# Will this change to a Trainium2 kernel pass its check?

The kernel runs 3 model parts in a row (siglip, confl, internlm) on the 8 cores of one Trainium2 chip. It is written with Tile and Bass and kept as a source tree under src/, which a build step joins into one file. The check builds it, runs it in the instruction-level simulator with the race detector on, and compares the outputs with a reference. The source before the change passes.

## The change

~~~diff
--- a/src/common/plan.py
+++ b/src/common/plan.py
@@ -44,12 +44,12 @@
     yield chain(86272, 94464, ("normS", BF, 128, 4, 288), ("normL", BF, 128, 8, 256))
     yield chain(94880, 128480, ("sw_qkv", BF, 128, 3, 9, 144), ("sw_o", BF, 128, 2, 1152), ("sw_up", BF, 128, 9, 538), ("sw_down", BF, 128, 5, 1152))
     yield chain(94464, 102656, ("v0", BF, 128, 32, 128))
-    yield chain(102656, 110848, ("iw_o", BF, 128, 2, 2048))
+    yield chain(102656, 110848, ("v1", BF, 128, 32, 128))
     yield chain(112096, 128480, ("v2", BF, 128, 32, 128), ("v3", BF, 128, 32, 128))
     yield chain(128480, 175584, ("cw_f1up", BF, 128, 8, 512), ("cw_f1down", BF, 128, 4, 1024), ("cw_qkv", BF, 128, 3, 8, 128), ("cw_o", BF, 128, 1, 1024),
                 ("cw_pw1", BF, 128, 2, 8, 128), ("cw_pw2", BF, 128, 1, 1024), ("cw_f2up", BF, 128, 8, 512), ("cw_f2down", BF, 128, 4, 1024))
     yield chain(128480, 144864, ("iw_qkv", BF, 128, 16, 512))
-    yield chain(144864, 153056, ("v1", BF, 128, 32, 128))
+    yield chain(144864, 153056, ("iw_o", BF, 128, 2, 2048))
     yield chain(175584, SLAB, ("kTc", BF, 128, 128, 128))
     yield chain(191968, 208352, ("rowT", BF, 1, 2048), ("sg_qkv", BF, 128, 3, 9, 144))
 def tables():
--- a/src/internlm/plan.py
+++ b/src/internlm/plan.py
@@ -1,8 +1,8 @@
-KEYS = 43
-W = KEYS + 7
-WO = W + 6
-KEY = (*range(KEYS, KEYS + 7), W + 7)
-VALS = (KEYS - 1, W + 9, W + 8, W + 10)
+FIRST = 43
+KEY = (*range(FIRST, FIRST + 5), FIRST + 14, FIRST + 15, FIRST + 16)
+W = FIRST + 8
+VALS = (FIRST + 5, FIRST + 6, FIRST + 7, FIRST + 17)
+WO = FIRST + 18
 KB, VB = 16, 32
 def vectors(vec, row, ins):
     for t in range(2):
--- a/src/prologue.py
+++ b/src/prologue.py
@@ -1,4 +1,5 @@
 from src.common import consts, vectors
+from src.common.exchange import ARRIVE
 from src.confl import plan as cplan
 from src.internlm import plan as iplan
 from src.siglip import entry, qkv
@@ -27,20 +28,27 @@
     nc.tensor.wait_ge(s.col_act, 1)
     vectors.columns(nc, a, vs, a["rowS"], ps, loaded, s.vec_pe, slice(18, None))
 def later(nc, a, s, stream, ins):
-    nc.sync.wait_ge(s.v_pe, 4)
+    wait = lambda sem, n: nc.sync.wait_ge(sem, ARRIVE * n)
+    wait(s.gat[0], 1)
+    iplan.keys(nc, a, stream, ins, range(2))
+    wait(s.sct[0][1], 2)
+    nc.sync.wait_ge(s.vec_pe, 3)
+    iplan.keys(nc, a, stream, ins, range(2, 5))
+    wait(s.sct[1][1], 2)
     iplan.values(nc, a, stream, ins, 0)
-    iplan.keys(nc, a, stream, ins, range(2))
-    nc.sync.wait_ge(s.vec_pe, 3)
-    nc.sync.wait_ge(s.up_pe, 1)
-    iplan.keys(nc, a, stream, ins, range(2, 7))
-    nc.sync.wait_ge(s.gat[1], 48)
+    wait(s.sct[0][1], 3)
+    iplan.values(nc, a, stream, ins, 1)
+    wait(s.sct[1][1], 3)
+    iplan.values(nc, a, stream, ins, 2)
+    wait(s.gat[1], 3)
     iplan.weights(nc, a, stream, ins)
+    iplan.keys(nc, a, stream, ins, range(5, 7))
+    wait(s.sct[1][1], 4)
+    iplan.keys(nc, a, stream, ins, range(7, 8))
+    wait(s.gat[1], 4)
+    iplan.values(nc, a, stream, ins, 3)
+    wait(s.gat[1], 6)
     iplan.last(nc, a, stream, ins)
-    iplan.keys(nc, a, stream, ins, range(7, 8))
-    iplan.values(nc, a, stream, ins, 2)
-    nc.sync.wait_ge(s.dn_pe, 40)
-    nc.sync.wait_ge(s.conv, 16)
-    iplan.values(nc, a, stream, ins, 1)
 def columns(nc, a, s, vt, vc):
     vectors.columns(nc, a, vt, a["rowT"], a.f32(4, vt.w), (s.vec_in3, 16 * len(vt.loads)), s.vec_pe)
     vectors.keep(nc, a.f32(4, vt.w), a["taps"][:, :], (s.vec_pe, 3), s.vec_dve)
--- a/src/schedule.py
+++ b/src/schedule.py
@@ -116,8 +116,7 @@
         send()
     key(7)
     warm(nc, a, 16, 0)
-def tail(nc, a, s, stream, ins, full):
-    iplan.values(nc, a, stream, ins, 3)
+def tail(nc, a, s, full):
     outputs.send(nc, s, full[2], a["y1_1"][:, :], 0, s.yout1)
     table(nc, a, ACT.Exp, 5)
     iqkv.project(nc, a, s, 6)
@@ -148,7 +147,7 @@
         prologue.first(nc, a, s, stream, ins, vs, vc, vt)
         prologue.later(nc, a, s, stream, ins)
         blocks(nc, a, s, stream, vs, vc, vt, full)
-        tail(nc, a, s, stream, ins, full)
+        tail(nc, a, s, full)
         mix.values(nc, a, s, stream)
         mix.project(nc, a, s, stream)
         mix.collect(nc, a, s)
--- a/src/siglip/plan.py
+++ b/src/siglip/plan.py
@@ -1,5 +1,5 @@
 from src.siglip.config import DH
-X0, X1, X2, X3, WQ, WK, WV, WO, UP, DOWN, DOWN_T, BO, BD, GM, BM = range(15)
+X0, X1, X2, X3, WQ, WK, WV, UP, DOWN, DOWN_T, WO, BO, BD, GM, BM = range(15)
 def vectors(vec, ins):
     g = lambda n: ins[f"siglip_{n}"]
     for n in ("b_a", "g_a"):
@@ -20,11 +20,11 @@
 def load_rest(nc, a, s, stream, ins):
     g = lambda n: ins[f"siglip_{n}"]
     put = lambda i, out, in_: stream.load(nc.sync, i, out, in_)
-    nc.sync.wait_ge(s.zero, 1)
-    put(WO, a["sw_o"][0:DH, :, :], g("w_o").rearrange("(h p) n -> p h n", p=DH))
     put(UP, a["sw_up"][:, :, :], rows(g("w_up"), 9))
     put(DOWN, a["sw_down"][:, 0:4, :], rows(g("w_down")[0:512, :], 4))
     put(DOWN_T, a["sw_down"][0:26, 4, :], g("w_down")[512:538, :])
+    nc.sync.wait_ge(s.zero, 1)
+    put(WO, a["sw_o"][0:DH, :, :], g("w_o").rearrange("(h p) n -> p h n", p=DH))
     for i, n in ((BO, "b_o"), (BD, "b_down"), (GM, "g_m"), (BM, "b_m")):
         put(i, a["brow"][:, i - BO, :], g(n).rearrange("(g w) -> g w", g=4))
 
~~~

## Review

The change moves iw_o and v1 in src/common/plan.py, renumbers stream indices in two plan files, and replaces the waits in later of src/prologue.py. Which tiles share the bytes around 86272 to 153056 in the slab plan, and how does chain place them?

~~~text
$ cat -n src/common/plan.py | sed -n '1,80p'
1	from concourse import mybir
2	BF, F = mybir.dt.bfloat16, mybir.dt.float32
3	SLAB = 208896
4	def chain(o, end, *items):
5	    out = {}
6	    for name, dtype, *shape in items:
7	        n = 4 if dtype == F else 2
8	        for s in shape[1:]:
9	            n *= s
10	        out[name] = (o, shape, dtype)
11	        o += -(-n // 32) * 32
12	    assert o <= end, (items[0][0], o, end)
13	    return out
14	def constants():
15	    yield chain(0, 2176, ("ident", BF, 128, 128), ("sel", BF, 128, 2, 32), ("gsum", F, 128, 128), ("selg", BF, 4, 128),
16	                ("perm", BF, 128, 128), ("fold", F, 128, 32), ("ident32", F, 128, 128), ("junk", F, 128, 8), ("ones", F, 128, 1))
17	    yield chain(2176, 11072, ("biasA", BF, 128, 9), ("gainA", F, 128, 9), ("colC", BF, 128, 96), ("vecS", F, 128, 64),
18	                ("vecC", F, 128, 96), ("taps", F, 128, 17), ("brow", BF, 4, 8, 288), ("qkvb", F, 128, 6), ("biasL", BF, 128, 4, 256))
19	def owner():
20	    both = lambda name, dtype, n: ((name + "0", dtype, 128, n), (name + "1", dtype, 128, n))
21	    yield chain(11072, 22528, ("xown", F, 128, 2, 288), *both("xn", BF, 288), *both("tmp", F, 288), ("normO", BF, 128, 2, 256),
22	                *both("hsend", BF, 288), ("st", F, 128, 2, 6), ("mv", F, 128, 2, 2), ("tot", F, 128, 2, 4), ("nw", F, 128, 2, 2, 4),
23	                *both("y0_", BF, 288), *both("y1_", BF, 256), ("y2", BF, 128, 256))
24	def exchange():
25	    both = lambda name, *shape: ((name + "0", BF, *shape), (name + "1", BF, *shape))
26	    yield chain(22528, 55296, *both("hall", 128, 8, 288), *both("part", 128, 2, 1152), *both("recv", 128, 2, 1152), *both("hid", 128, 5, 256))
27	    yield chain(22528, 50176, ("h1", BF, 128, 9, 512), ("xnat", BF, 128, 4, 1152), ("xn1_0", BF, 128, 1152), ("xn1_1", BF, 128, 1152),
28	                ("st1", F, 128, 4, 3, 6), ("mv1", F, 128, 4, 2), ("nx1", F, 128, 2, 2), ("nw1", F, 128, 2, 2, 2), ("x64", BF, 64, 1152))
29	    yield chain(50176, 55296, ("y2all", BF, 128, 8, 256))
30	def scratch():
31	    yield chain(55296, 67776, ("qT", BF, 128, 2, 512), ("kT", BF, 128, 2, 512), ("V", BF, 128, 4, 144), ("P", BF, 128, 3, 512),
32	                ("PT", BF, 128, 2, 512), ("mixT", BF, 128, 2, 512), ("sm", F, 128, 4, 4))
33	    yield chain(55296, 67776, ("rowS", BF, 1, 5632))
34	    yield chain(67776, 86272, ("cs", BF, 128, 2, 4, 32), ("cexp", BF, 128, 8, 128), ("cosT", BF, 128, 512), ("sinT", BF, 128, 512),
35	                ("swap", BF, 128, 128), ("diag", BF, 128, 15, 128), ("uT", BF, 128, 526), ("qraw", BF, 128, 512), ("kraw", BF, 128, 512),
36	                ("vraw", BF, 128, 2, 256), ("rt", F, 128, 2, 256), ("sig", F, 128, 2, 256), ("cst", F, 128, 4, 6), ("cmv", F, 128, 4, 2),
37	                ("csq", F, 128, 2, 4), ("ctot", F, 128, 2, 4), ("cstall", F, 128, 8, 8), ("cn", BF, 128, 4, 128))
38	    yield chain(68288, 70336, ("inverse", BF, 128, 3, 128))
39	    yield chain(77536, 86272, ("rowL", BF, 4, 10, 256))
40	    yield chain(67776, 86272, ("it1", F, 128, 256), ("it2", F, 128, 128), ("rot", F, 128, 128), ("prod", F, 128, 256), ("vT", BF, 128, 128),
41	                ("vN", BF, 128, 128), ("qI", BF, 128, 128, 2), ("sT", F, 128, 256), ("im", F, 128, 4), ("isum", F, 128, 8),
42	                ("iP", F, 128, 2, 128), ("iPb", BF, 128, 2, 128), ("idiag", BF, 128, 2, 128), ("iPT", BF, 128, 128, 2), ("mixI", BF, 128, 256))
43	def weights():
44	    yield chain(86272, 94464, ("normS", BF, 128, 4, 288), ("normL", BF, 128, 8, 256))
45	    yield chain(94880, 128480, ("sw_qkv", BF, 128, 3, 9, 144), ("sw_o", BF, 128, 2, 1152), ("sw_up", BF, 128, 9, 538), ("sw_down", BF, 128, 5, 1152))
46	    yield chain(94464, 102656, ("v0", BF, 128, 32, 128))
47	    yield chain(102656, 110848, ("iw_o", BF, 128, 2, 2048))
48	    yield chain(112096, 128480, ("v2", BF, 128, 32, 128), ("v3", BF, 128, 32, 128))
49	    yield chain(128480, 175584, ("cw_f1up", BF, 128, 8, 512), ("cw_f1down", BF, 128, 4, 1024), ("cw_qkv", BF, 128, 3, 8, 128), ("cw_o", BF, 128, 1, 1024),
50	                ("cw_pw1", BF, 128, 2, 8, 128), ("cw_pw2", BF, 128, 1, 1024), ("cw_f2up", BF, 128, 8, 512), ("cw_f2down", BF, 128, 4, 1024))
51	    yield chain(128480, 144864, ("iw_qkv", BF, 128, 16, 512))
52	    yield chain(144864, 153056, ("v1", BF, 128, 32, 128))
53	    yield chain(175584, SLAB, ("kTc", BF, 128, 128, 128))
54	    yield chain(191968, 208352, ("rowT", BF, 1, 2048), ("sg_qkv", BF, 128, 3, 9, 144))
55	def tables():
56	    for part in (constants, owner, exchange, scratch, weights):
57	        yield from part()
~~~

Chain packs in 32-byte steps: v1 now covers 102656 to 110848, where sw_o and the start of sw_up lie, and iw_o covers 144864 to 153056, where cw_qkv and cw_o lie. Hazards: overwritten SigLIP or conformer weights, kTc over rowT and sg_qkv, counts and indices. What stands around later in prologue.py?

~~~text
$ cat -n src/prologue.py | sed -n '1,60p'
1	from src.common import consts, vectors
2	from src.confl import plan as cplan
3	from src.internlm import plan as iplan
4	from src.siglip import entry, qkv
5	from src.siglip import plan as splan
6	def first(nc, a, s, stream, ins, vs, vc, vt):
7	    splan.vectors(vs, ins)
8	    vectors.load(nc.scalar, vs, a["rowS"], s.vec_in)
9	    splan.load(nc, a, stream, ins)
10	    consts.make(nc, a, s)
11	    nc.sync.wait_ge(*stream.at(splan.WV))
12	    splan.load_rest(nc, a, s, stream, ins)
13	    pid = nc.sync.partition_id()
14	    cplan.load(nc, a, stream, ins, pid)
15	    cplan.vectors(vc, vt, ins, pid)
16	    iplan.vectors(vc, vt, ins)
17	    vectors.load(nc.sync, vt, a["rowT"], s.vec_in3)
18	    vectors.load_columns(nc.sync, vc, a["colC"], s.vec_in2)
19	    nc.tensor.wait_ge(s.con_dve, 1)
20	    ps, loaded = a.f32(7, vs.w), (s.vec_in, 16 * len(vs.loads))
21	    vectors.columns(nc, a, vs, a["rowS"], ps, loaded, s.vec_pe, slice(0, 18))
22	    nc.scalar.wait_ge(s.vec_pe, 1)
23	    nc.scalar.copy(a["biasA"][:, :], ps[:, 0:9])
24	    nc.scalar.copy(a["gainA"][:, :], ps[:, 9:18]).then_inc(s.col_act, 1)
25	    qkv.clear(nc, a, s)
26	    entry.residual_load(nc, a, s, ins, nc.gpsimd.partition_id())
27	    nc.tensor.wait_ge(s.col_act, 1)
28	    vectors.columns(nc, a, vs, a["rowS"], ps, loaded, s.vec_pe, slice(18, None))
29	def later(nc, a, s, stream, ins):
30	    nc.sync.wait_ge(s.v_pe, 4)
31	    iplan.values(nc, a, stream, ins, 0)
32	    iplan.keys(nc, a, stream, ins, range(2))
33	    nc.sync.wait_ge(s.vec_pe, 3)
34	    nc.sync.wait_ge(s.up_pe, 1)
35	    iplan.keys(nc, a, stream, ins, range(2, 7))
36	    nc.sync.wait_ge(s.gat[1], 48)
37	    iplan.weights(nc, a, stream, ins)
38	    iplan.last(nc, a, stream, ins)
39	    iplan.keys(nc, a, stream, ins, range(7, 8))
40	    iplan.values(nc, a, stream, ins, 2)
41	    nc.sync.wait_ge(s.dn_pe, 40)
42	    nc.sync.wait_ge(s.conv, 16)
43	    iplan.values(nc, a, stream, ins, 1)
44	def columns(nc, a, s, vt, vc):
45	    vectors.columns(nc, a, vt, a["rowT"], a.f32(4, vt.w), (s.vec_in3, 16 * len(vt.loads)), s.vec_pe)
46	    vectors.keep(nc, a.f32(4, vt.w), a["taps"][:, :], (s.vec_pe, 3), s.vec_dve)
47	    vectors.keep(nc, a["colC"][:, 0 : vc.w], a["vecC"][:, 0 : vc.w], (s.vec_in2, 16 * len(vc.loads)), s.vec_dve)
48	    for eng in (nc.scalar, nc.vector):
49	        eng.wait_ge(s.vec_dve, 3)
~~~

The slab plan gave the overlaps of v1 and iw_o; the second open matter is the numbering of the stream indices. What do keys, values, weights and last in src/internlm/plan.py load, and by which index?

~~~text
$ cat -n src/internlm/plan.py | sed -n '1,60p'
1	KEYS = 43
2	W = KEYS + 7
3	WO = W + 6
4	KEY = (*range(KEYS, KEYS + 7), W + 7)
5	VALS = (KEYS - 1, W + 9, W + 8, W + 10)
6	KB, VB = 16, 32
7	def vectors(vec, row, ins):
8	    for t in range(2):
9	        vec.add(f"ilm_g{t}", ins["internlm_g_a"][1024 * t : 1024 * t + 1024], 8)
10	    for n in ("cos", "sin"):
11	        row.add(n, ins[f"internlm_{n}"][0, :], starts=(0, 64))
12	def keys(nc, a, stream, ins, chunks):
13	    src = ins["internlm_k_past"].rearrange("b k s e -> s (b k) e")
14	    for c in chunks:
15	        stream.load(nc.sync, KEY[c], a["kTc"][:, KB * c : KB * c + KB, :], src[:, KB * c : KB * c + KB, :])
16	def values(nc, a, stream, ins, c):
17	    src = ins["internlm_v_past"].rearrange("b k s e -> s (b k) e")
18	    stream.load(nc.sync, VALS[c], a[f"v{c}"][:, :, :], src[:, VB * c : VB * c + VB, :])
19	def weights(nc, a, stream, ins):
20	    lo, i = 0, W
21	    for n in ("w_q", "w_k", "w_v"):
22	        w = ins[f"internlm_{n}"]
23	        for t in range(2):
24	            out = a["iw_qkv"][:, 8 * t : 8 * t + 8, lo : lo + w.shape[1]]
25	            stream.load(nc.sync, i, out, w[1024 * t : 1024 * t + 1024, :].rearrange("(p c) n -> p c n", c=8))
26	            i += 1
27	        lo += w.shape[1]
28	def last(nc, a, stream, ins):
29	    stream.load(nc.sync, WO, a["iw_o"][:, :, :], ins["internlm_w_o"].rearrange("(g p) n -> p g n", p=128))
~~~

The third open matter is the order of engines and who reads the tiles. In which order does src/schedule.py issue the work?

~~~text
$ cat -n src/schedule.py | sed -n '1,80p'
1	from concourse import mybir
2	from src import prologue
3	from src.common import outputs, own, plan, vectors
4	from src.common.arena import Arena
5	from src.common.sems import Sems
6	from src.common.stream import Stream
7	from src.common.warm import table, warm
8	from src.confl import attn, chain, conv, ff, tables
9	from src.confl import plan as cplan
10	from src.confl import qkv as cqkv
11	from src.internlm import keys, mix, scores, spread
12	from src.internlm import plan as iplan
13	from src.internlm import qkv as iqkv
14	from src.siglip import attn as sattn
15	from src.siglip import chain as schain
16	from src.siglip import ff as sff
17	from src.siglip import start
18	ACT = mybir.ActivationFunctionType
19	BF = mybir.dt.bfloat16
20	def blocks(nc, a, s, stream, vs, vc, vt, full):
21	    S, C = (lambda n: a["vecS"][:, vs.col[n] :]), (lambda n: a["vecC"][:, vc.col[n] :])
22	    C1 = lambda n: C(n)[:, 0:1]
23	    key = lambda c: keys.chunk(nc, a, s, stream, c, (4, 7))
24	    got = lambda h, k, factor: chain.collect(nc, a, s, h, k, factor)
25	    take = lambda h: chain.handover(nc, a, s, h, 1, 288)
26	    go = lambda h, k, n: chain.settle(nc, a, s, h, k, n)
27	    out = lambda h, k: own.launch(nc, a, s, h, k, 256)
28	    def finish():
29	        vectors.keep(nc, a.f32(7, vs.w), a["vecS"][:, 0 : vs.w], (s.vec_pe, 2), s.vec_dve)
30	        for eng in (nc.scalar, nc.vector, nc.tensor):
31	            eng.wait_ge(s.vec_dve, 1)
32	    start.run(nc, a, s, stream, S("b_q"), finish)
33	    sattn.run(nc, a, s, stream)
34	    table(nc, a, ACT.Gelu_apprx_tanh, 0)
35	    schain.collect(nc, a, s, 0)
36	    schain.settle(nc, a, s, 0)
37	    own.launch(nc, a, s, 0, 0, 288)
38	    nc.tensor.wait_ge(s.at_x, 4)
39	    tables.norms(nc, a, s, stream)
40	    nc.vector.wait_ge(s.tab_act, 11)
41	    nc.tensor.wait_ge(s.tab_act, 11)
42	    prologue.columns(nc, a, s, vt, vc)
43	    schain.collect(nc, a, s, 1)
44	    up_bias = a["vecS"][:, vs.col["b_up"] : vs.col["b_up"] + 4], S("b_up_t")
45	    sff.up(nc, a, s, stream, 0, up_bias, {0: lambda: schain.settle(nc, a, s, 1), 1: lambda: own.launch(nc, a, s, 1, 0, 288)})
46	    tables.expand(nc, a, s, stream, a["taps"])
47	    cqkv.clear(nc, a, s)
48	    sff.down(nc, a, s, stream, 0, {})
49	    sff.up(nc, a, s, stream, 1, up_bias, {3: lambda: take(0), 4: lambda: go(0, 1, 0)})
50	    sff.down(nc, a, s, stream, 1, {1: lambda: out(0, 1)})
51	    table(nc, a, ACT.Silu, 1)
52	    tables.turn(nc, a, s)
53	    up1 = lambda h, hooks: ff.up(nc, a, s, stream, h, "f1", 10 + 4 * h, 2, C("b_f1up"), cplan.F1UP, hooks)
54	    down1 = lambda h, hooks: ff.down(nc, a, s, stream, h, "f1", 10 + 4 * h, (24 + 4 * h, 18 + 4 * h, 6), cplan.F1DOWN, hooks)
55	    up1(0, {2: lambda: take(1), 3: lambda: go(1, 1, 0)})
56	    down1(0, {0: lambda: out(1, 1)})
57	    nc.tensor.wait_ge(s.tab_dve, 3)
58	    key(0)
59	    up1(1, {1: lambda: got(0, 2, 0.5), 2: lambda: go(0, 2, 1), 3: lambda: own.launch(nc, a, s, 0, 2, 256, False)})
60	    down1(1, {})
61	    cqkv.project(nc, a, s, stream, 0, 3, (26, 6), C1, {1: lambda: got(1, 2, 0.5), 2: lambda: go(1, 2, 1)})
62	    out(1, 2)
63	    cqkv.rotate(nc, a, s, 0)
64	    cqkv.project(nc, a, s, stream, 1, 3, (26, 6), C1)
65	    table(nc, a, ACT.Exp, 2)
66	    cqkv.rotate(nc, a, s, 1)
67	    for h in range(2):
68	        outputs.send(nc, s, full[0], a[f"y0_{h}"][:, :], h, s.yout0)
69	    attn.run(nc, a, s, stream, 8, 4, (32, 26, 6))
70	    table(nc, a, ACT.Sigmoid, 3)
71	    for h in range(2):
72	        got(h, 3, 1.0)
73	        go(h, 3, 2)
74	        out(h, 3)
75	    key(1)
76	    nc.tensor.wait_ge(s.dn_act, 30)
77	    nc.tensor.wait_ge(s.dn_dve, 10)
78	    conv.glu(nc, a, s, stream, 0, 4, C1)
79	    key(2)
80	    conv.glu(nc, a, s, stream, 1, 4, C1)
~~~

The order of work also depends on the later part of the schedule. What do tail and the body in src/schedule.py issue from line 80 on?

~~~text
$ cat -n src/schedule.py | sed -n '80,159p'
80	    conv.glu(nc, a, s, stream, 1, 4, C1)
81	    table(nc, a, ACT.Silu, 4)
82	    nc.tensor.wait_ge(s.kt_act, 6)
83	    conv.taps(nc, a, s)
84	    iqkv.angles(nc, a)
85	    for c in (3, 4):
86	        keys.chunk(nc, a, s, stream, c, (2, 3))
87	    conv.norm(nc, a, s, C1)
88	    nc.tensor.wait_ge(s.kt_act, 10)
89	    for j, h in enumerate((1, 0)):
90	        conv.project(nc, a, s, stream, h, (40 + 4 * j, 30 + 2 * j, 10 + 2 * j), {})
91	    nc.tensor.wait_ge(s.cv_dve, 4)
92	    for h in (1, 0):
93	        got(h, 4, 1.0)
94	        go(h, 4, 3)
95	        out(h, 4)
96	        key(6 - h)
97	    up2 = lambda j, h, hooks: ff.up(nc, a, s, stream, h, "f2", 18 + 4 * j, 5, C("b_f2up"), cplan.F2UP, hooks)
98	    down2 = lambda j, h, hooks, later=None: ff.down(nc, a, s, stream, h, "f2", 18 + 4 * j, (48 + 4 * j, 34 + 4 * j, 14), cplan.F2DOWN, hooks, later)
99	    for t in range(2):
100	        iqkv.fold(nc, a, s, stream, C(f"ilm_g{t}"), t)
101	    up2(0, 1, {})
102	    down2(0, 1, {})
103	    up2(1, 0, {3: lambda: got(1, 5, 0.5)})
104	    def last_norm():
105	        own.average(nc, a, s, 1, 5)
106	        chain.final(nc, a, s, 1, 5)
107	        spread.square(nc, a, s)
108	    def last_spread():
109	        spread.average(nc, a, s, 11)
110	        spread.normalize(nc, a, s)
111	    rest = []
112	    down2(1, 0, {0: last_norm, 2: last_spread}, rest)
113	    spread.launch(nc, a, s)
114	    nc.gpsimd.wait_ge(s.gat[1], 96)
115	    for send in rest:
116	        send()
117	    key(7)
118	    warm(nc, a, 16, 0)
119	def tail(nc, a, s, stream, ins, full):
120	    iplan.values(nc, a, stream, ins, 3)
121	    outputs.send(nc, s, full[2], a["y1_1"][:, :], 0, s.yout1)
122	    table(nc, a, ACT.Exp, 5)
123	    iqkv.project(nc, a, s, 6)
124	    iqkv.rotate(nc, a, s)
125	    scores.cached(nc, a, s, lambda: own.total(nc, a, s, 0, 5, 256))
126	    scores.softmax(nc, a, s, lambda: own.update(nc, a, s, 0, 5, 256, 0.5))
127	    nc.sync.wait_ge(s.yout0, 16 * 8)
128	    nc.sync.wait_ge(s.il_pe, 8)
129	    nc.sync.nop().then_inc(s.fin, 1)
130	    nc.scalar.wait_ge(s.yout1, 16 * 4)
131	    nc.scalar.nop().then_inc(s.fin1, 1)
132	    own.average(nc, a, s, 0, 5)
133	    chain.final(nc, a, s, 0, 5)
134	    nc.gpsimd.wait_ge(s.y_dve, 4)
135	    outputs.send(nc, s, full[1], a["y1_0"][:, :], 0, s.yout2)
136	def run(tc, ins, outs):
137	    nc = tc.nc
138	    ins = {n: t[(slice(None),) * len(t.shape)] for n, t in ins.items()}
139	    a = Arena(nc, plan.SLAB)
140	    for table in plan.tables():
141	        a.place(table)
142	    s, stream = Sems(tc), Stream(tc)
143	    vs, vc, vt = vectors.Vectors(), vectors.Columns(), vectors.Vectors()
144	    rows = (outs[0], outs[1][0:256, :], outs[1][256:512, :])
145	    full = [nc.dram_tensor(f"full{i}", list(o.shape), BF) for i, o in enumerate(rows)]
146	    done = {(s.fin, 1): [full[0][:, :]], (s.fin1, 1): [full[2][:, :]], (s.fin3, 1): [full[1][:, :]], (s.fin2, 1): a.listed(None, range(8))}
147	    with tc.tile_critical(name="layers", done=done):
148	        prologue.first(nc, a, s, stream, ins, vs, vc, vt)
149	        prologue.later(nc, a, s, stream, ins)
150	        blocks(nc, a, s, stream, vs, vc, vt, full)
151	        tail(nc, a, s, stream, ins, full)
152	        mix.values(nc, a, s, stream)
153	        mix.project(nc, a, s, stream)
154	        mix.collect(nc, a, s)
155	        outputs.send_blocks(nc, s, a["y2all"][:, :, :], a["y2"][:, :], s.last)
156	        nc.scalar.wait_ge(s.yout2, 16 * 4)
157	        nc.scalar.nop().then_inc(s.fin3, 1)
158	        nc.gpsimd.wait_ge(s.sent, 16 * (1 + 24 + 12 + 16 + 4 + 1))
159	        nc.gpsimd.wait_ge(s.last, 16)
~~~

The new waits use gat and sct with a factor ARRIVE. Where are gat, sct and ARRIVE set, incremented, waited on and cleared over the whole of src?

~~~text
$ grep -rnE 'ARRIVE|\bgat\b|\bsct\b' src
src/prologue.py:36:    nc.sync.wait_ge(s.gat[1], 48)
src/schedule.py:114:    nc.gpsimd.wait_ge(s.gat[1], 96)
src/internlm/mix.py:2:from src.common.exchange import ARRIVE
src/internlm/mix.py:34:    sem, rounds = ((s.sct[1][0], 7), (s.sct[1][1], 7), (s.conv, 2), (s.free, 2))[n]
src/internlm/mix.py:35:    return sem, ARRIVE * rounds
src/internlm/spread.py:29:    exchange.gather(nc, s, a["hall1"][:, :, 0:256], a["hsend1"][:, 0:256], s.gat[1])
src/internlm/qkv.py:3:from src.common.exchange import ARRIVE
src/internlm/qkv.py:25:    t.wait_ge(s.gat[1], ARRIVE * arrived)
src/common/mlp.py:3:from src.common.exchange import ARRIVE
src/common/mlp.py:7:    t.wait_ge(s.gat[h], ARRIVE * arrived)
src/common/mlp.py:48:    exchange.scatter(nc, s, a[f"recv{h}"][:, u : u + 1, 0:D], a[f"part{h}"][:, u : u + 1, 0:D], s.sct[h][u])
src/common/own.py:3:from src.common.exchange import ARRIVE
src/common/own.py:11:        t.wait_ge(s.sct[h][u], ARRIVE * (k + 1))
src/common/own.py:52:    exchange.gather(nc, s, a[f"hall{h}"][:, :, 0:W], a[f"hsend{h}"][:, 0:W], s.gat[h])
src/common/own.py:54:        nc.gpsimd.wait_ge(s.gat[h], ARRIVE * (k + 1))
src/common/exchange.py:1:ARRIVE = 16
src/common/exchange.py:8:    assert i.ins.remote_sem_inc() == ARRIVE, i.ins.remote_sem_inc()
src/common/sems.py:18:        self.gat, self.sct = (self.gat0, self.gat1), ((self.sct00, self.sct01), (self.sct10, self.sct11))
src/confl/conv.py:3:from src.common.exchange import ARRIVE
src/confl/conv.py:14:    t.wait_ge(s.gat[h], ARRIVE * arrived)
src/confl/conv.py:45:    v.wait_ge(s.conv, ARRIVE)
src/confl/qkv.py:3:from src.common.exchange import ARRIVE
src/confl/qkv.py:12:    t.wait_ge(s.gat[h], ARRIVE * arrived)
src/siglip/attn.py:15:    nc.gpsimd.wait_ge(s.free, exchange.ARRIVE)
~~~

The grep printed ARRIVE = 16 and the gat and sct increments through exchange.gather and exchange.scatter. The index order is now the question: how does Stream map an index to a semaphore and a count, and does it demand consecutive order?

~~~text
$ cat -n src/common/stream.py | sed -n '1,60p'
1	RING = 16
2	class Stream:
3	    def __init__(self, tc):
4	        self.ring = [tc.alloc_semaphore(f"load{i}") for i in range(RING)]
5	    def at(self, i):
6	        return self.ring[i % RING], 16 * (i // RING + 1)
7	    def load(self, eng, i, out, in_):
8	        if i >= RING:
9	            eng.wait_ge(self.ring[i % RING], 16 * (i // RING))
10	        eng.dma_start(out=out, in_=in_).then_inc(self.ring[i % RING], 16)
~~~

Stream uses 16 semaphores; load i waits for 16*(i//16) on ring i mod 16, so a gap in the numbers would stall a later load. New numbers begin at 43, old VALS[0] was 42. Does src/confl/plan.py load 42, or is it left empty?

~~~text
$ cat -n src/confl/plan.py | sed -n '1,60p'
1	from concourse import bass
2	from src.confl.config import TAPS
3	(F1UP, F1DOWN, WQ, WK, WV, WO, COS, SIN, B_F1, B_O, PW1U, PW1G, PW2, B_PW2, F2UP, F2DOWN, B_F2, NORMS) = range(15, 33)
4	ROW = {"b_f1down": (B_F1, 4), "b_o": (B_O, 5), "b_pw2": (B_PW2, 6), "b_f2down": (B_F2, 7)}
5	NORM = ("f1", "a", "c", "f2", "out")
6	def vectors(vec, row, ins, pid):
7	    g = lambda n: ins[f"confl_{n}"]
8	    for n in ("b_f1up", "b_f2up"):
9	        vec.add(n, g(n), 4)
10	    for n in ("b_q", "b_k", "b_v", "g_dw", "b_dw"):
11	        vec.add(n, g(n))
12	    for i, n in enumerate(("b_u", "b_gate")):
13	        vec.add(n, g("b_pw1")[bass.ds(pid * 128 + 1024 * i, 128)])
14	    row.add("taps", g("taps").rearrange("j c -> (j c)"), 1, TAPS)
15	def rows(w, k):
16	    return w.rearrange("(p c) n -> p c n", c=k)
17	def load(nc, a, stream, ins, pid):
18	    g = lambda n: ins[f"confl_{n}"]
19	    put = lambda i, out, in_: stream.load(nc.sync, i, out, in_)
20	    row = lambda n: put(ROW[n][0], a["brow"][:, ROW[n][1], 0:256], g(n).rearrange("(g w) -> g w", g=4))
21	    put(F1UP, a["cw_f1up"][:, :, :], rows(g("w_f1up"), 8))
22	    put(F1DOWN, a["cw_f1down"][:, :, :], rows(g("w_f1down"), 4))
23	    for i, n in enumerate("qkv"):
24	        put(WQ + i, a["cw_qkv"][:, i, :, :], rows(g(f"w_{n}"), 8))
25	    put(WO, a["cw_o"][:, :, :], rows(g("w_o"), 1))
26	    for i, n in enumerate(("cos", "sin")):
27	        put(COS + i, a["cs"][:, i, :, :], g(n).rearrange("(p t) e -> p t e", t=4))
28	    row("b_f1down")
29	    row("b_o")
30	    for i in range(2):
31	        put(PW1U + i, a["cw_pw1"][:, i, :, :], rows(g("w_pw1"), 8)[:, :, bass.ds(pid * 128 + 1024 * i, 128)])
32	    put(PW2, a["cw_pw2"][:, :, :], rows(g("w_pw2"), 1))
33	    row("b_pw2")
34	    put(F2UP, a["cw_f2up"][:, :, :], rows(g("w_f2up"), 8))
35	    put(F2DOWN, a["cw_f2down"][:, :, :], rows(g("w_f2down"), 4))
36	    row("b_f2down")
37	    for i, n in enumerate(NORM):
38	        for j in range(2):
39	            put(NORMS + 2 * i + j, a["rowL"][:, 2 * i + j, :], g(("g_", "b_")[j] + n).rearrange("(g w) -> g w", g=4))
~~~

The conformer plan has names 15 to 32 and ten norm rows from NORMS = 32, so it ends at 41 and does not load 42. By the printed numbers KEY[6] becomes 43 + 15 = 58, on ring 10, which needs 48. The list of stream loads still has to be complete, because ring 10 decides whether load 58 can start. Which lines of the whole of src start a DMA, touch the ring, or load through a stream?

~~~text
$ grep -rnE 'dma_start|\.ring|stream\.load|alloc_semaphore|clear|RING|\bload\(' src
src/prologue.py:8:    vectors.load(nc.scalar, vs, a["rowS"], s.vec_in)
src/prologue.py:9:    splan.load(nc, a, stream, ins)
src/prologue.py:14:    cplan.load(nc, a, stream, ins, pid)
src/prologue.py:17:    vectors.load(nc.sync, vt, a["rowT"], s.vec_in3)
src/prologue.py:25:    qkv.clear(nc, a, s)
src/schedule.py:47:    cqkv.clear(nc, a, s)
src/schedule.py:163:    nc.sync.dma_start(out=outs[2][:, :], in_=a["y2all"][:, :, :].rearrange("p q w -> p (q w)"))
src/internlm/plan.py:15:        stream.load(nc.sync, KEY[c], a["kTc"][:, KB * c : KB * c + KB, :], src[:, KB * c : KB * c + KB, :])
src/internlm/plan.py:18:    stream.load(nc.sync, VALS[c], a[f"v{c}"][:, :, :], src[:, VB * c : VB * c + VB, :])
src/internlm/plan.py:25:            stream.load(nc.sync, i, out, w[1024 * t : 1024 * t + 1024, :].rearrange("(p c) n -> p c n", c=8))
src/internlm/plan.py:29:    stream.load(nc.sync, WO, a["iw_o"][:, :, :], ins["internlm_w_o"].rearrange("(g p) n -> p g n", p=128))
src/common/outputs.py:12:    eng.dma_start(out=view(out), in_=view(full))
src/common/stream.py:1:RING = 16
src/common/stream.py:4:        self.ring = [tc.alloc_semaphore(f"load{i}") for i in range(RING)]
src/common/stream.py:6:        return self.ring[i % RING], 16 * (i // RING + 1)
src/common/stream.py:7:    def load(self, eng, i, out, in_):
src/common/stream.py:8:        if i >= RING:
src/common/stream.py:9:            eng.wait_ge(self.ring[i % RING], 16 * (i // RING))
src/common/stream.py:10:        eng.dma_start(out=out, in_=in_).then_inc(self.ring[i % RING], 16)
src/common/vectors.py:23:        eng.dma_start(out=tile[:, lo : lo + k], in_=ap.rearrange("(p k) -> p k", k=k)).then_inc(sem, 16)
src/common/vectors.py:24:def load(eng, vec, row, sem):
src/common/vectors.py:26:        eng.dma_start(out=row[:, lo : lo + n], in_=ap.rearrange("(r n) -> r n", r=1)).then_inc(sem, 16)
src/common/sems.py:13:            setattr(self, n, tc.alloc_semaphore(n))
src/common/sems.py:15:            setattr(self, n, [tc.alloc_semaphore(f"{n}{h}") for h in range(2)])
src/common/sems.py:17:            setattr(self, n, tc.alloc_semaphore(n, fresh=True))
src/confl/plan.py:17:def load(nc, a, stream, ins, pid):
src/confl/plan.py:19:    put = lambda i, out, in_: stream.load(nc.sync, i, out, in_)
src/confl/qkv.py:37:def clear(nc, a, s):
src/build.py:76:        return load(module).resolve(there, f"{path_of(self.name)}:{line}")
src/build.py:88:            home, new = load(self.modules[n.value.id]).resolve(n.attr, at)
src/build.py:158:def load(name):
src/build.py:164:            load(m)
src/build.py:169:    load("src.main")
src/siglip/plan.py:13:def load(nc, a, stream, ins):
src/siglip/plan.py:17:        stream.load(nc.sync, X0 + t, a["xnat"][:, t, :], x[:, t, :])
src/siglip/plan.py:19:        stream.load(nc.sync, WQ + i, a["sw_qkv"][:, i, :, :], rows(g(n), 9))
src/siglip/plan.py:22:    put = lambda i, out, in_: stream.load(nc.sync, i, out, in_)
src/siglip/qkv.py:7:def clear(nc, a, s):
src/siglip/entry.py:43:        nc.gpsimd.dma_start(out=a["x64"][16 * t : 16 * t + 16, :], in_=ins["siglip_x"][bass.ds(pid * 16 + 128 * t, 16), :]).then_inc(s.res_in, 16)
~~~

No other stream load appeared, so 42 has no loader in the changed source. The race hazards remain: when do mlp.down and its sends follow the last read of SigLIP weights?

~~~text
$ cat -n src/common/mlp.py | sed -n '1,60p'
1	from concourse import mybir
2	from src.common import exchange, tokens
3	from src.common.exchange import ARRIVE
4	ACT = mybir.ActivationFunctionType
5	def up(nc, a, s, h, n, K, w, sizes, func, bias, arrived, loaded, hooks):
6	    t, hall, hid = nc.tensor, a[f"hall{h}"], a[f"hid{h}"]
7	    t.wait_ge(s.gat[h], ARRIVE * arrived)
8	    t.wait_ge(*loaded)
9	    for m, rows in enumerate(sizes):
10	        ps = a.f32((n + m) % 2, 256)
11	        if n + m > 1:
12	            t.wait_ge(s.up_act, n + m - 1)
13	        for c in range(K):
14	            i = t.matmul(ps[0:rows, :], w(c, m), tokens.half(hall, c), start=c == 0, stop=c == K - 1)
15	        i.then_inc(s.up_pe, 1)
16	        nc.scalar.wait_ge(s.up_pe, n + m + 1)
17	        nc.scalar.activation(hid[0:rows, m, :], ps[0:rows, :], func, bias=bias(m)[0:rows, 0:1]).then_inc(s.up_act, 1)
18	        hooks.get(m, lambda: None)()
19	def pieces(D):
20	    return [(u, lo, min(512, D - lo)) for u in range(2) for lo in range(0, D, 512)]
21	def down(nc, a, s, h, n, D, lhs, sizes, w, ready, loaded, both, hooks, later=None):
22	    t, part, count = nc.tensor, a[f"part{h}"], len(pieces(D)) // 2
23	    t.wait_ge(*loaded)
24	    t.wait_ge(s.dn_act, n[1])
25	    t.wait_ge(s.dn_dve, n[2])
26	    for q, (u, lo, cols) in enumerate(pieces(D)):
27	        ps, dve = a.f32(2 + q % 2, cols), both and q % 2
28	        if q > 1:
29	            t.wait_ge(*((s.dn_dve, n[2] + q // 2) if dve else (s.dn_act, n[1] + (q // 2 if both else q - 1))))
30	        for m, rows in enumerate(sizes):
31	            if q == 0 or (u == 1 and lo == 0):
32	                t.wait_ge(*ready[m] if q == 0 else ready[-1])
33	            i = t.matmul(ps, lhs(m, u), w[0:rows, m, lo : lo + cols], start=m == 0, stop=m == len(sizes) - 1)
34	        i.then_inc(s.dn_pe, 1)
35	        eng = nc.vector if dve else nc.scalar
36	        eng.wait_ge(s.dn_pe, n[0] + q + 1)
37	        out = part[:, u, lo : lo + cols]
38	        (eng.tensor_copy(out, ps) if dve else eng.copy(out, ps)).then_inc(s.dn_dve if dve else s.dn_act, 1)
39	        hooks.get(q, lambda: None)()
40	        if q % count == count - 1:
41	            u and hooks.get("last", lambda: None)()
42	            copies = n[1] + (q // 2 if both else q) + 1, n[2] + ((q + 1) // 2 if both else 0)
43	            send = lambda u=u, copies=copies: scatter(nc, a, s, h, u, D, copies)
44	            send() if later is None else later.append(send)
45	def scatter(nc, a, s, h, u, D, copies):
46	    nc.gpsimd.wait_ge(s.dn_act, copies[0])
47	    nc.gpsimd.wait_ge(s.dn_dve, copies[1])
48	    exchange.scatter(nc, s, a[f"recv{h}"][:, u : u + 1, 0:D], a[f"part{h}"][:, u : u + 1, 0:D], s.sct[h][u])
~~~

mlp.down sends part 1 of h after the copies of all its products, so sct[h][1] follows those reads on the sending core. For the stall hazard, which wait does keys.chunk place on the tensor engine, and with which index?

~~~text
$ cat -n src/internlm/keys.py | sed -n '1,40p'
1	from src.internlm import plan
2	GROUP = 8
3	def chunk(nc, a, s, stream, c, banks):
4	    t = nc.tensor
5	    t.wait_ge(*stream.at(plan.KEY[c]))
6	    for i in range(2):
7	        ps, n = a.b16(banks[i]), 2 * c + i
8	        if n > 1:
9	            t.wait_ge(s.kt_act, n - 1)
10	        for b in range(GROUP):
11	            x = t.transpose(ps[:, b * 128 : b * 128 + 128], a["kTc"][:, GROUP * n + b, :], a["ident"][:, :])
12	        x.then_inc(s.kt_pe, 1)
13	        nc.scalar.wait_ge(s.kt_pe, n + 1)
14	        nc.scalar.copy(a["kTc"][:, GROUP * n : GROUP * n + GROUP, :].rearrange("p b s -> p (b s)"), ps).then_inc(s.kt_act, 1)
~~~

The reads of sw_o remain as a hazard for v1. Where does src/siglip/attn.py read sw_o?

~~~text
$ cat -n src/siglip/attn.py | sed -n '1,40p'
1	from src.common import attention, exchange, mlp, own, vectors
2	from src.siglip import plan
3	from src.siglip.config import D, DH
4	def run(nc, a, s, stream):
5	    q = lambda hd, t: a["qT"][:, hd, t * 128 : t * 128 + 128]
6	    k = lambda hd: a["kT"][:, hd, :]
7	    v = lambda c, hd: a["V"][:, c, hd * DH : hd * DH + DH]
8	    mix = lambda hd, h: a["mixT"][0:DH, hd, h * 256 : h * 256 + 256]
9	    bias = lambda hd: a["qkvb"][0:DH, 4 + hd : 5 + hd]
10	    for sem in (s.qk_dve, s.qk_act, s.v_act, s.v_dve):
11	        nc.tensor.wait_ge(sem, 2)
12	    nc.gpsimd.wait_ge(s.v_pe, 4)
13	    nc.gpsimd.wait_ge(s.res_pe, 2)
14	    exchange.credit(nc, s, s.free, *(a[n][:] for n in ("recv0", "recv1", "hall0", "hall1")))
15	    nc.gpsimd.wait_ge(s.free, exchange.ARRIVE)
16	    nc.tensor.wait_ge(s.res_act, 2)
17	    attention.run(nc, a, s, 0, q, k, v, mix, bias, DH, 0, 5, lambda: project(nc, a, s, stream, 0))
18	    project(nc, a, s, stream, 1)
19	    loaded = [stream.at(i) for i in (plan.BO, plan.BD, plan.GM, plan.BM)]
20	    vectors.spread(nc, a, (4, 7, 4, 7), a["brow"][:, 0:4, :], a["normS"], loaded, (s.tab_pe, 0), (s.tab_act, 0))
21	    nc.tensor.wait_ge(s.tab_act, 4)
22	    nc.vector.wait_ge(s.res_act, 2)
23	    nc.vector.wait_ge(s.tab_act, 4)
24	    for h in range(2):
25	        own.prepare(nc, a, h, a["normS"][:, 0, :])
26	def project(nc, a, s, stream, h):
27	    lhs = lambda m, u: a["mixT"][:, m, h * 256 + u * 128 : h * 256 + u * 128 + 128]
28	    ready = [(s.at_x, 2 * h + 1), (s.at_x, 2 * h + 2)]
29	    mlp.down(nc, a, s, h, (6 * h, 3 * h, 3 * h), D, lhs, [128, 128], a["sw_o"], ready, stream.at(plan.WO), True, {})
~~~

The printed lines show keys.chunk on the tensor engine waiting for stream.at(KEY[c]). Ring 10 receives 16 from loads 10 and 26, since 42 has no loader, while load 58 waits for 48. Does the check stop on this?

## Verdict

1. The change swaps v1 and iw_o, replaces the waits in later, and renumbers loads: internlm now uses 43 to 61; before, v0 was KEYS - 1 = 42.
2. v1 (102656 to 110848) lies on sw_o and sw_up. It waits for sct[0][1] round 3; v0 and v2 wait for sct[1][1] rounds 2 and 3. mlp.py lines 40 to 48 send part 1 after the copies of all products, so SigLIP reads have likely ended on every core. iw_o lies on cw_qkv and cw_o and waits for gat[1] round 6, which spread.launch sends (schedule.py line 113) ahead of the last f2 sends, those of half 0 (lines 115 and 116). No race seen; how a round of 16 splits over the cores was not read.
3. Key 4 covers rowT behind vec_pe 3; keys 5 and 6 cover sg_qkv behind gat[1] round 3.
4. The heaviest risk is the ring. stream.py line 9 makes load i wait for 16*(i//16) on ring i mod 16. Conformer loads end at NORMS + 9 = 41; the first internlm load is 43. Nothing loads 42.
5. KEY[6] = 43 + 15 = 58: ring 10 must reach 48. Its earlier loads are 10 and 26, giving 16 + 16 = 32. nc.sync stops there, ahead of key 7, v3 and iw_o.
6. key(6) in schedule.py line 96 waits on the tensor engine for load 58, so it waits for ever: deadlock.

Forecast: deadlock.

## The check

~~~text
tile_stack_siglip_confl_internlm.py: 41 modules, 1428 lines
E   concourse.bass_interp.DeadlockException: Deadlock detected!
Core 6 deadlocked waiting for Sem194 (load10), sem=32 is_ge 48 in I-412
Core 6 deadlocked waiting for Sem155 (kt_pe), sem=12 is_ge 13 in I-2915
Core 6 deadlocked waiting for Sem194 (load10), sem=32 is_ge 64 in I-2905
Core 6 deadlocked waiting for Sem169 (own_pe1), sem=10 is_ge 11 in I-3098
Core 6 deadlocked waiting for Sem105 (dn_act), sem=34 is_ge 36 in I-3016
(cores stuck: [0, 1, 2, 3, 4, 5, 6, 7]; every core's waits and its program are in check.log)
1 failed
~~~

## Finding the cause

The check stopped with a deadlock: load10 stands at 32 and I-412 waits for 48, while I-2905 waits for 64, in the waits printed for core 6; all eight cores are stuck. This is load 58 and the key(6) wait on it. Does the kernel pass when the internlm numbers begin at 42, the first free one?

The message names load10 at 32, awaited at 48 and at 64. Stream.load (src/common/stream.py, line 9) makes load i wait for 16*(i//16) on ring i mod 16. The change replaced KEYS = 43, with v0 at KEYS - 1 = 42, by FIRST = 43 with all loads counted upward from it, so nothing loads 42; the conformer ends at NORMS + 9 = 41. Ring 10 gets 16 from load 10 and 16 from load 26, 32 in all. KEY[6] = FIRST + 15 = 58 needs 16*3 = 48 and never starts on nc.sync. keys.chunk (src/internlm/keys.py, line 5) waits on the tensor engine for its completion at 16*4 = 64; the other printed waits are likely consequences of that stall.

~~~diff
--- a/src/internlm/plan.py
+++ b/src/internlm/plan.py
@@ -1,4 +1,4 @@
-FIRST = 43
+FIRST = 42
 KEY = (*range(FIRST, FIRST + 5), FIRST + 14, FIRST + 15, FIRST + 16)
 W = FIRST + 8
 VALS = (FIRST + 5, FIRST + 6, FIRST + 7, FIRST + 17)
~~~

The internlm loads become 42 to 60 in the order in which later issues them, so load 58 (now key 7) finds ring 10 filled by 10, 26 and 42. The deadlock should go, and the check likely passes, as no race was found in the moved tiles.

~~~text
tile_stack_siglip_confl_internlm.py: 41 modules, 1428 lines
Relative error of output 0 in the simulator: 3.649e-03
Relative error of output 1 in the simulator: 4.975e-03
Relative error of output 2 in the simulator: 6.490e-03
1 passed
~~~

## Why

The change fails in the load numbering of src/internlm/plan.py. Stream.load in src/common/stream.py makes load i, from 16 on, wait until semaphore i mod 16 has reached 16*(i//16). The conformer's loads end at 41, and the change starts the internlm loads at FIRST = 43, so nothing loads 42. Semaphore load10 therefore gets 16 from load 10 and 16 from load 26, while load 58, KEY[6], waits on nc.sync for 48; the tensor engine's wait for that key needs 64. The failed run printed load10 at 32 against both 48 and 64. Changing only FIRST to 42, with the moved tiles and new waits kept, made the check pass. In these runs, internlm numbering that left 42 unused stalled load 58, while numbering that used 42 to 60 without a gap held.

Read before the verdict: src/common/plan.py:1-80, src/prologue.py:1-60, src/internlm/plan.py:1-60, src/schedule.py:1-80, src/schedule.py:80-159, src/common/stream.py:1-60, src/confl/plan.py:1-60, src/common/mlp.py:1-60, src/internlm/keys.py:1-40, src/siglip/attn.py:1-40.
